# Will this change to a Trainium2 kernel pass its check?

The kernel runs 3 model parts in a row (olmo, olmoed, whisper) on the 8 cores of one Trainium2 chip. It is written with Tile and Bass and kept as a source tree under src/, which a build step joins into one file. The check builds it, runs it in the instruction-level simulator with the race detector on, and compares the outputs with a reference. The source before the change passes.

## The change

~~~diff
--- a/src/olmo/config.py
+++ b/src/olmo/config.py
@@ -10,6 +10,6 @@
 GAP_FEED = 600
 GAP_SEND, GAP_SETTLE = 9500, 9500
 START = "first half"
-LIMITS = {"y_0": ("experts", 2)}
-SETTLE_LIMITS = {}
+LIMITS = {"y_0": ("attention 2", 0)}
+SETTLE_LIMITS = {"y2_0": ("attention 2", 2)}
 
--- a/src/olmoed/config.py
+++ b/src/olmoed/config.py
@@ -5,6 +5,6 @@
 LANE_BANKS = (6, 7)
 EXPERTS = 4
 GAP_SEND = 8000
-LIMITS = {}
+LIMITS = {"ss_2": ("attention 2", 4), "mix_2": ("attention 2", 5), "h": ("experts", 0)}
 GAP = 600
 
--- a/src/olmoed/plan.py
+++ b/src/olmoed/plan.py
@@ -6,8 +6,8 @@
     out = {"qk": stream.k_tiles([w["w_q"], w["w_k"]]), "v": stream.k_tiles(w["w_v"]), "o": stream.k_tiles(w["w_o"])}
     stream.mark("attention 2")
     return out
-def expert_blocks(stream, w, count):
-    loads = [[stream.k_tiles(w[k][e]) for k in EXPERTS] for e in range(count)]
+def expert_blocks(stream, w, experts):
+    loads = {e: [stream.k_tiles(w[k][e]) for k in EXPERTS] for e in experts}
     stream.mark("experts")
-    return [lambda e=e, i=i: Block(*loads[e], WIDTH * i, 2 * i, i == 1) for e in range(count) for i in range(2)]
+    return [lambda e=e, i=i: Block(*loads[e], WIDTH * i, 2 * i, i == 1) for e in experts for i in range(2)]
 
--- a/src/olmoed/stages.py
+++ b/src/olmoed/stages.py
@@ -31,9 +31,9 @@
 class Block:
     def __init__(self, arena, lane, stream, w, vec):
         self.arena, self.lane, self.vec = arena, lane, vec
-        self.weights = plan.attention_weights(stream, w)
-    def ask_experts(self, stream, w):
-        self.blocks = plan.expert_blocks(stream, w, config.EXPERTS)
+        self.weights, self.blocks = plan.attention_weights(stream, w), []
+    def ask_experts(self, stream, w, experts):
+        self.blocks = [*self.blocks, *plan.expert_blocks(stream, w, experts)]
     def parts(self):
         lane = self.lane
         return dict(zip(("ss_2", "mix_2"), parts(lane, ("mix_all_2",)))) | {"h": own_part(lane, "h_all_2", 1)}
--- a/src/schedule.py
+++ b/src/schedule.py
@@ -40,7 +40,11 @@
         blocks = olmo_plan.glu_blocks(stream, w1)
         block = olmoed.Block(arena, lane(0, olmoed_config.LANE_BANKS, olmoed_config.LIMITS), stream, w2, vec)
         memory = whisper_memory.Memory(arena, stream, w3, vec)
-        block.ask_experts(stream, w2)
+        block.ask_experts(stream, w2, range(3))
+        last = whisper.Block(arena, lane(1, whisper_config.BANKS, whisper_config.LIMITS), stream, w3, vec3)
+        last.ask_first()
+        block.ask_experts(stream, w2, [3])
+        last.ask_rest()
         stream.allow("start", -2)
         x_nat.append(olmo.load_x(arena, w1, 1))
         stream.allow("start", -1)
@@ -72,8 +76,6 @@
         finish(feed_b)
         memory.banks = whisper_config.LATE_BANKS
         stores = [olmo.store(arena, t, g, outs[0], (6, 7)) for g, t in enumerate((a, b))]
-        last = whisper.Block(arena, lane(1, whisper_config.BANKS, {}), stream, w3, vec3)
-        last.load()
         def open_last():
             line.open(block.late_parts() | last.first_parts())
             yield 300, 0
--- a/src/whisper/block.py
+++ b/src/whisper/block.py
@@ -10,14 +10,16 @@
     def __init__(self, arena, lane, stream, w, vec):
         self.arena, self.lane, self.nc, self.stream, self.w = arena, lane, arena.nc, stream, w
         self.vec = lambda k: vec[f"whisper_{k}"]
-    def load(self):
+    def ask_first(self):
         s, w = self.stream, self.w
-        at = plan.own_columns(self.nc.sync)
+        self.at = plan.own_columns(self.nc.sync)
         self.wt = {k: s.k_tiles(w[f"w_{k}"]) for k in ("q", "k", "v")}
-        self.wt["o"] = plan.self_out(s, w["w_o"], at)
+        self.wt["o"] = plan.self_out(s, w["w_o"], self.at)
+    def ask_rest(self):
+        s, w = self.stream, self.w
         self.slot = s.scratch([P, 16, 256])
         self.wt["cq"] = s.k_tiles(w["w_cq"])
-        self.wt["co"] = plan.cross_out(s, w["w_co"], at)
+        self.wt["co"] = plan.cross_out(s, w["w_co"], self.at)
         self.wt |= {k: s.k_tiles(w[f"w_{k}"]) for k in ("up", "down")}
         s.mark("end")
     def prepare(self):
@@ -42,7 +44,6 @@
         self.send(name, x)
     def enter(self, mine):
         self.input = self.send("x", mine)
-        self.stream.allow("end")
         self.own = self.arena.sb("own_3", [P, 2, c.T], F32)
         self.nc.vector.tensor_copy(self.own[:], mine[:, :, : c.T])
         yield 300, 3000
--- a/src/whisper/config.py
+++ b/src/whisper/config.py
@@ -2,6 +2,7 @@
 SCALE = 0.125
 T = 96
 D = 1280
+LIMITS = {"x": ("end", 0)}
 KT = 10
 OWNERS = 5
 HEADS = 5
~~~

## Review

The diff moves the requests of whisper.Block weights forward in src/schedule.py and adds LIMITS tuples passed to lane(). This look reads the hunk's surroundings: which order do the stream requests, marks and allow calls take, and what does lane() do with its limits?

~~~text
$ cat -n src/schedule.py | sed -n '1,80p'
1	from src.common.arena import Arena, Lane
2	from src.common.consts import ENGINES, P
3	from src.common.order import chain, finish, weave
4	from src.common.rope import tables
5	from src.common.stream import Stream
6	from src.common.transpose import to_natural
7	from src.common.vectors import Vectors, load_all
8	from src.olmo import config as olmo_config
9	from src.olmo import plan as olmo_plan
10	from src.olmo import stages as olmo
11	from src.olmoed import config as olmoed_config
12	from src.olmoed import stages as olmoed
13	from src.whisper import block as whisper
14	from src.whisper import config as whisper_config
15	from src.whisper import memory as whisper_memory
16	from src.whisper import plan as whisper_plan
17	ORDERED = {ENGINES.PE, ENGINES.Activation, ENGINES.DVE, ENGINES.Pool, ENGINES.SP}
18	def load_rope(arena, w1, w2):
19	    raw = [arena.sb(n, [P, 3, 64]) for n in ("cos_raw", "sin_raw")]
20	    gains = arena.sb("gain_rows", [1, 2, 512])
21	    loads = []
22	    for i, (w, part) in enumerate(((w1, slice(0, 2)), (w2, slice(2, 3)))):
23	        loads += [(t[:, part, :], w[k].rearrange("(g p) e -> p g e", p=P)) for k, t in zip(("cos", "sin"), raw)]
24	        loads += [(gains[:, i, 256 * j : 256 * (j + 1)], w[k].unsqueeze(0)) for j, k in enumerate(("g_qn", "g_kn"))]
25	    load_all(arena.tc, arena.nc.scalar, loads, [*raw, gains], "rope")
26	    return lambda i: tables(arena, i, 5, gains[:, i // 2, :], *(t[:, i, :] for t in raw))
27	def run(tc, ins, outs):
28	    nc = tc.nc
29	    layers = {n: {k.removeprefix(n + "_"): v for k, v in ins.items() if k.startswith(n + "_")} for n in ("olmo", "olmoed", "whisper")}
30	    w1, w2, w3 = layers.values()
31	    with tc.manual_schedule(engines=ORDERED):
32	        arena = Arena(tc)
33	        stream, vec, vec3 = Stream(arena), Vectors(arena, 1), Vectors(arena, 2)
34	        pid = nc.vector.partition_id()
35	        x_nat = [olmo.load_x(arena, w1, 0)]
36	        table = load_rope(arena, w1, w2)
37	        lane = lambda i, banks, limits: Lane(arena, i, banks, stream, limits)
38	        weights = olmo_plan.attention_weights(stream, w1)
39	        stream.mark("start")
40	        blocks = olmo_plan.glu_blocks(stream, w1)
41	        block = olmoed.Block(arena, lane(0, olmoed_config.LANE_BANKS, olmoed_config.LIMITS), stream, w2, vec)
42	        memory = whisper_memory.Memory(arena, stream, w3, vec)
43	        block.ask_experts(stream, w2)
44	        stream.allow("start", -2)
45	        x_nat.append(olmo.load_x(arena, w1, 1))
46	        stream.allow("start", -1)
47	        for name, src in (("olmo_g_a2", w1["g_a2"]), ("olmo_g_m2", w1["g_m2"]), ("olmoed_g_a", w2["g_a"]), ("olmoed_g_m", w2["g_m"]), ("whisper_b_ck", w3["b_ck"])):
48	            vec.add(name, src)
49	        gates = arena.sb("gates", [P, olmoed_config.EXPERTS])
50	        vec.load(nc.sync, [(gates, w2["gates"]), (memory.bias, w3["b_cv"].partition_broadcast(P))])
51	        stream.allow(olmo_config.START)
52	        values, made = [arena.sb(f"values_{i}", [P, 256]) for i in range(3)], []
53	        def aside():
54	            vec.flip(5)
55	            made.append(table(2))
56	            yield 300, 0
57	        first = olmo.Layer(arena, lane(0, olmo_config.LANE_BANKS, olmo_config.LIMITS), vec)
58	        line = arena.line
59	        line.open(first.parts())
60	        finish(first.attend(x_nat, weights, [lambda: table(0), lambda: table(1)], values[:2], aside()))
61	        a, b = (olmo.TokenTile(first, g) for g in range(2))
62	        def open_next():
63	            line.open(a.parts(lanes[0]) | block.parts() | b.parts(lanes[1]))
64	            yield 300, 0
65	        lanes = [lane(i, olmo_config.SETTLE_BANKS, c) for i, c in enumerate((olmo_config.SETTLE_LIMITS, {}))]
66	        lanes = [lane(i, olmo_config.SETTLE_BANKS, c) for i, c in enumerate((olmo_config.SETTLE_LIMITS, {}))]
67	        feed = a.feed(blocks, olmo_config.GAP_FEED)
68	        finish(weave(feed, chain(first.attend_second(), open_next())))
69	        feed_b, fill = b.feed(blocks, 0), memory.fill()
70	        side = weave(chain(a.send(lanes[0]), a.settle(lanes[0])), chain(feed_b, fill))
71	        rest = weave(block.attend(a.x, made[0], values[2:], pid), side)
72	        finish(feed_b)
73	        memory.banks = whisper_config.LATE_BANKS
74	        stores = [olmo.store(arena, t, g, outs[0], (6, 7)) for g, t in enumerate((a, b))]
75	        last = whisper.Block(arena, lane(1, whisper_config.BANKS, {}), stream, w3, vec3)
76	        last.load()
77	        def open_last():
78	            line.open(block.late_parts() | last.first_parts())
79	            yield 300, 0
80	        side = chain(b.send(lanes[1]), rest, b.settle(lanes[1]), open_last(), *stores)
~~~

Lines 35-80 show that last was built at line 75, after finish(feed_b), and that lanes receive the limits through Lane at line 37. The lines do not show what allow and a limit do. Stream, imported at line 5, decides it: how are requests placed, held back and issued?

~~~text
$ cat -n src/common/stream.py | sed -n '1,80p'
1	from collections import deque
2	from concourse import mybir
3	from src.common.layout import SLOT_BYTES, SLOTS
4	SLOT = SLOT_BYTES // 2
5	ROW = 512
6	class Weights:
7	    def __init__(self, stream, uses):
8	        self.stream, self.views, self.uses = stream, [], uses
9	    def __getitem__(self, k):
10	        while k >= len(self.views):
11	            self.stream.start()
12	        return self.views[k]
13	    def done(self):
14	        self.uses -= 1
15	        self.stream.pump()
16	class Stream:
17	    def __init__(self, arena):
18	        self.arena, self.nc, self.tc = arena, arena.nc, arena.tc
19	        self.next, self.owner = 0, [None] * SLOTS
20	        self.queue, self.gate, self.started, self.limit, self.marks = deque(), None, 0, 0, {}
21	        self.loaded = [self.tc.alloc_semaphore(f"loaded{i}") for i in range(SLOTS)]
22	    def free(self):
23	        owner = self.owner[self.next % SLOTS]
24	        return owner is None or owner.uses <= 0
25	    def pump(self):
26	        while self.queue and self.started < self.limit and self.free():
27	            self.start()
28	    def start(self):
29	        self.started += 1
30	        self.queue.popleft()()
31	    def mark(self, name):
32	        self.marks[name] = self.started + len(self.queue)
33	    def allow(self, mark, more=0, behind=None):
34	        self.limit, self.gate = max(self.limit, self.marks[mark] + more), behind
35	        self.pump()
36	    def take(self, weights):
37	        i = self.next % SLOTS
38	        self.next += 1
39	        assert self.owner[i] is None or self.owner[i].uses <= 0, f"slot {i} is taken before its last reader (load {self.next}, {self.owner[i].uses} uses left)"
40	        self.owner[i] = weights
41	        return i, self.arena.slot(i)
42	    def load(self, weights, pieces):
43	        i, slot = self.take(weights)
44	        with self.tc.tile_critical(name=f"load{self.next}", done={(self.loaded[i], 16 * len(pieces)): [slot[:]]}) as section:
45	            for view, src in pieces:
46	                self.nc.sync.dma_start(out=view(slot), in_=src).then_inc(self.loaded[i], 16)
47	        if self.gate is not None:
48	            info = mybir.DependencyInfo(mybir.DependencyClass.Sync, mybir.DependencyReason.DATA)
49	            self.tc.add_manual_dep(section, self.gate.ins.name, info, reason="the stream pauses for an exchange")
50	            self.gate = None
51	        return slot
52	    def scratch(self, shape):
53	        out = Weights(self, 1)
54	        view = lambda t: t[:, : shape[1] * shape[2]].rearrange("p (a b) -> p a b", a=shape[1])
55	        self.queue.append(lambda: out.views.append(view(self.take(out)[1])))
56	        return out
57	    def k_tiles(self, ws, cols=None, first=0, count=None, uses=1, width=None):
58	        ws = ws if isinstance(ws, list) else [ws]
59	        count = count or ws[0].shape[0] // 128
60	        cols = cols or slice(0, width or ws[0].shape[1])
61	        width = cols.stop - cols.start
62	        total = width * len(ws)
63	        out, per_slot = Weights(self, uses), SLOT // total
64	        def start(j, n):
65	            pieces = []
66	            for i, w in enumerate(ws):
67	                for c in range(0, width, ROW if width > 2 * ROW else width):
68	                    e = min(c + ROW, width) if width > 2 * ROW else width
69	                    src = w[first + 128 * j : first + 128 * (j + n), cols.start + c : cols.start + e].rearrange("(j p) c -> p j c", p=128)
70	                    view = lambda t, a=i * width + c, b=i * width + e: t[:, : n * total].rearrange("p (j c) -> p j c", j=n)[:, :, a:b]
71	                    pieces.append((view, src))
72	            slot = self.load(out, pieces)
73	            out.views += [slot[:, k * total : (k + 1) * total] for k in range(n)]
74	        for j in range(0, count, per_slot):
75	            self.queue.append(lambda j=j: start(j, min(per_slot, count - j)))
76	        return out
~~~

Lines 3-37 of src/schedule.py build Arena and Lane objects from src/common/arena.py, with the limits passed on. The lines read there do not show where the memory is placed. This look asks: where do tiles and lane banks lie, and how does Lane use limits?

~~~text
$ cat -n src/common/arena.py | sed -n '1,80p'
1	from contextlib import ExitStack
2	from math import prod
3	import concourse.bass as bass
4	from src.common.consts import AXIS_X, BF16, F32, P, Consts
5	from src.common.exchange import Line
6	from src.common.layout import SLOT_BYTES, SLOTS, build_plan
7	BANK_BYTES = 2048
8	SIZES = {BF16: 2, F32: 4}
9	class Arena:
10	    def __init__(self, tc):
11	        self.tc, self.nc = tc, tc.nc
12	        self.plan, self.ring_at = build_plan()
13	        self.stack = ExitStack()
14	        self.sbuf = self.stack.enter_context(tc.tile_pool(name="sbuf", bufs=1))
15	        self.psum = self.stack.enter_context(tc.tile_pool(name="psum", bufs=1, space=bass.MemoryType.PSUM))
16	        self.made, self.line = 0, Line(tc)
17	        self.consts = Consts(self)
18	    def _tile(self, pool, name, shape, dtype, offset):
19	        self.made += 1
20	        name = f"{name.replace('.', '_l')}_{self.made}"
21	        return pool.tile(shape, dtype, name=name, tag=name, offset=offset)
22	    def sb(self, name, shape, dtype=BF16):
23	        at, size = self.plan[name]
24	        assert prod(shape[1:]) * SIZES[dtype] <= size, (name, shape)
25	        return self._tile(self.sbuf, name, shape, dtype, at)
26	    def slot(self, i):
27	        assert i < SLOTS
28	        return self._tile(self.sbuf, f"slot{i}", [P, SLOT_BYTES // 2], BF16, self.ring_at + i * SLOT_BYTES)
29	    def bank(self, n, shape, dtype=F32, banks=1):
30	        assert prod(shape[1:]) * SIZES[dtype] <= banks * BANK_BYTES, shape
31	        return self._tile(self.psum, f"bank{n}", shape, dtype, n * BANK_BYTES)
32	    def close(self):
33	        self.stack.close()
34	class Lane:
35	    def __init__(self, arena, index, banks, stream, limits):
36	        self.arena, self.tc, self.nc, self.consts = arena, arena.tc, arena.nc, arena.consts
37	        self.index, self.banks, self.axis = index, dict(zip("UV", banks)), AXIS_X
38	        self.stream, self.limits = stream, limits
39	    def sb(self, name, shape, dtype=BF16):
40	        return self.arena.sb(f"{name}.{self.index}", shape, dtype)
41	    def bank(self, which, shape, dtype=F32):
42	        return self.arena.bank(self.banks[which], shape, dtype)
43	    @property
44	    def phase(self):
45	        return self.arena.line.phase
46	    def close(self, name):
47	        tile = self.phase[name]
48	        self.phase.close(name)
49	        if name in self.limits:
50	            probe = self.arena.sb("probe", [1, 1], F32)
51	            inst = self.nc.gpsimd.tensor_copy(probe[:], first(tile))
52	            self.stream.allow(*self.limits[name], behind=inst)
53	def first(tile):
54	    ap = tile[:1]
55	    while len(ap.shape) > 2:
56	        ap = ap[:, 0]
57	    return ap[:, :1]
~~~

Stream is a first-in first-out ring: load takes slot next modulo SLOTS and asserts at line 39 that its owner has no uses left, and a limit gates the next load behind a gpsimd probe (arena.py lines 49-52). Line, imported in arena.py line 5, owns the phases: what does close wait for?

~~~text
$ cat -n src/common/exchange.py | sed -n '1,80p'
1	from src.common.consts import GROUPS
2	ROWS = "R p f -> S p R f"
3	ON_ROWS = "R p f -> S (R p) f"
4	SPREAD = "R t S c -> S t R c"
5	class Phase:
6	    def __init__(self, tc, parts):
7	        self.parts, self.incs, self.left = parts, dict.fromkeys(parts, 0), set(parts)
8	        outs = [t[:] for tiles in parts.values() for t in tiles]
9	        self.context = tc.collective(replica_groups=GROUPS, shared_outs=outs, sems=len(parts))
10	        self.handle = self.context.__enter__()
11	        self.sems = dict(zip(parts, self.handle.sems))
12	    def __getitem__(self, name):
13	        return self.parts[name][0]
14	    def gather(self, name, mine, pattern, i=0):
15	        self.incs[name] += self.handle.remote_dma_broadcast_einops(self.parts[name][i][:], mine, remote_sem=self.sems[name], repeat=pattern)
16	    def spread(self, name, mine, pattern, rows):
17	        self.incs[name] += self.handle.remote_dma_broadcast_einops(self[name][:rows], mine, remote_sem=self.sems[name], rearrange=pattern)
18	    def close(self, name):
19	        self.handle.wait_inc(self.sems[name], self.incs[name], acquire=[t[:] for t in self.parts[name]])
20	        self.left.remove(name)
21	        if not self.left:
22	            self.context.__exit__(None, None, None)
23	class Line:
24	    def __init__(self, tc):
25	        self.tc, self.phase = tc, None
26	    def open(self, parts):
27	        assert self.phase is None or not self.phase.left, f"still open: {self.phase.left}"
28	        self.phase = Phase(self.tc, parts)
~~~

arena.py lines 45-52 probe the phase tile of the named close on gpsimd. The diff adds the limit x at mark end and removes allow from enter in src/whisper/block.py, which those lines do not show. This look asks: where is x closed in that block, in which order are weights used, and when is the scratch slot released?

~~~text
$ cat -n src/whisper/block.py | sed -n '1,80p'
1	from src.common.consts import F32, P
2	from src.whisper import config as c
3	from src.whisper import plan
4	from src.whisper.cross import cross_attention, merge, merge_part
5	from src.whisper.ffn import feed, finish, parts, split_own
6	from src.whisper.norm import layer_norm, own_part, send_own
7	from src.whisper.project import accumulate, add_own
8	from src.whisper.selfattn import heads_part, project_heads, self_attention
9	class Block:
10	    def __init__(self, arena, lane, stream, w, vec):
11	        self.arena, self.lane, self.nc, self.stream, self.w = arena, lane, arena.nc, stream, w
12	        self.vec = lambda k: vec[f"whisper_{k}"]
13	    def load(self):
14	        s, w = self.stream, self.w
15	        at = plan.own_columns(self.nc.sync)
16	        self.wt = {k: s.k_tiles(w[f"w_{k}"]) for k in ("q", "k", "v")}
17	        self.wt["o"] = plan.self_out(s, w["w_o"], at)
18	        self.slot = s.scratch([P, 16, 256])
19	        self.wt["cq"] = s.k_tiles(w["w_cq"])
20	        self.wt["co"] = plan.cross_out(s, w["w_co"], at)
21	        self.wt |= {k: s.k_tiles(w[f"w_{k}"]) for k in ("up", "down")}
22	        s.mark("end")
23	    def prepare(self):
24	        nc = self.nc
25	        self.bias_v = self.arena.sb("bias_v", [P, c.COLS])
26	        self.q_self, self.q_cross = (self.arena.sb(n, [P, c.HEADS, c.T]) for n in ("q_self", "q_cross"))
27	        nc.sync.dma_start(out=self.bias_v[:], in_=self.w["b_v"].partition_broadcast(P))
28	        for q in (self.q_self, self.q_cross):
29	            nc.gpsimd.memset(q[:], 0.0)
30	    def first_parts(self):
31	        return {"x": own_part(self.lane, "x4T", P, "sums_x")}
32	    def parts(self):
33	        arena, out = self.arena, {"heads": heads_part(self.arena), "merge": merge_part(self.arena)}
34	        return out | {k: own_part(self.lane, f"x_all_{k}", c.T, f"sums_{k}") for k in ("c", "m")} | parts(self.slot[0])
35	    def send(self, name, x):
36	        x, self.sums = send_own(self.lane, name, x)
37	        self.x = x[:, : c.KT, : c.T]
38	        return x
39	    def send_own(self, name):
40	        x = self.lane.sb("x", [P, 2, c.T])
41	        self.nc.vector.tensor_copy(x[:], self.own[:])
42	        self.send(name, x)
43	    def enter(self, mine):
44	        self.input = self.send("x", mine)
45	        self.stream.allow("end")
46	        self.own = self.arena.sb("own_3", [P, 2, c.T], F32)
47	        self.nc.vector.tensor_copy(self.own[:], mine[:, :, : c.T])
48	        yield 300, 3000
49	    def attend(self):
50	        lane, nc, v = self.lane, self.nc, self.vec
51	        h = layer_norm(lane, self.x, self.sums, v("g_a"), v("b_a"))
52	        yield 300, 2400
53	        heads = yield from self_attention(lane, h, self.wt, {"q": v("b_q"), "k": v("b_k")}, self.bias_v, self.q_self, (0, 1, 2, 3, 7))
54	        y = yield from project_heads(lane, heads, self.wt["o"])
55	        for k in ("q", "k", "v"):
56	            self.wt[k].done()
57	        add_own(nc, self.own, y, v("b_o"))
58	        self.send_own("c")
59	        yield 1500, 3000
60	    def cross(self, memory):
61	        lane, v = self.lane, self.vec
62	        h = layer_norm(lane, self.x, self.sums, v("g_c"), v("b_c"))
63	        yield 300, 2400
64	        partial = yield from cross_attention(lane, h, self.wt["cq"], v("b_cq"), self.q_cross, memory)
65	        mixed = yield from merge(lane, partial)
66	        y = lane.bank("U", [P, 2, c.T])
67	        accumulate(self.nc, y, [(self.wt["co"][k], mixed[:, k, :]) for k in range(c.KT)])
68	        self.wt["co"].done()
69	        add_own(self.nc, self.own, y, v("b_co"))
70	        self.send_own("m")
71	        yield 2000, 3000
72	    def feed(self, out):
73	        lane, v = self.lane, self.vec
74	        h = layer_norm(lane, self.x, self.sums, v("g_m"), v("b_m"))
75	        terms = split_own(lane, self.own, v("b_down"))
76	        yield 300, 2400
77	        every = yield from feed(lane, h, self.wt, v("b_up"))
78	        finish(lane, every, terms, out)
~~~

The stream order in stream.py lines 26-41 follows the request order, which the diff changes for the experts of olmoed. The lines read so far do not show that class. This look asks: in src/olmoed/stages.py, when are expert weights taken and released, and where are ss_2, mix_2 and h closed?

~~~text
$ cat -n src/olmoed/stages.py | sed -n '1,80p'
1	import concourse.bass as bass
2	from src.common.consts import ACT, ALU, CORES, F32, P
3	from src.common.glu import glu
4	from src.common.heads import Heads, parts
5	from src.common.norms import inverse_root, own_part, send_own
6	from src.common.reduce import partials_part, send_partials, sum_received
7	from src.olmoed import config, plan
8	def scaled_input(arena, x, gain):
9	    h = arena.sb("hT_2", [P, 16, P])
10	    for k in range(16):
11	        arena.nc.scalar.mul(h[:, k, :], x[:, k, :], gain[:, k : k + 1])
12	    return h
13	def input_factor(lane, x):
14	    nc, c = lane.nc, lane.consts
15	    total = lane.bank("V", [1, P])
16	    for k in range(0, 16, 4):
17	        sq = lane.sb(("sq_a", "sq_b")[k // 4 % 2], [P, 4, P])
18	        nc.scalar.activation(sq[:], x[:, k : k + 4, :], ACT.Square)
19	        for i in range(4):
20	            nc.tensor.matmul(total[:], c.ones[:, :1], sq[:, i, :], start=k + i == 0, stop=k + i == 15)
21	    row = lane.sb("row_0", [1, P], F32)
22	    nc.scalar.copy(row[:], total[:])
23	    yield 1100, 600
24	    return token_factor(lane, row[:], c.ones32[:1, :1])
25	def token_factor(lane, rows, ones):
26	    column = lane.bank("V", [P, 1])
27	    lane.nc.tensor.matmul(column[:], rows, ones, start=True, stop=True)
28	    r = lane.sb("r", [P, 1], F32)
29	    inverse_root(lane, r[:], column[:], 2048, config.EPS)
30	    return r[:]
31	class Block:
32	    def __init__(self, arena, lane, stream, w, vec):
33	        self.arena, self.lane, self.vec = arena, lane, vec
34	        self.weights = plan.attention_weights(stream, w)
35	    def ask_experts(self, stream, w):
36	        self.blocks = plan.expert_blocks(stream, w, config.EXPERTS)
37	    def parts(self):
38	        lane = self.lane
39	        return dict(zip(("ss_2", "mix_2"), parts(lane, ("mix_all_2",)))) | {"h": own_part(lane, "h_all_2", 1)}
40	    def late_parts(self):
41	        return {"sum_2": partials_part(self.arena, "rs_in_2")}
42	    def attend(self, x, table, values, pid):
43	        arena, lane, nc, vec = self.arena, self.lane, self.lane.nc, self.vec
44	        h, kT = scaled_input(arena, x, vec["olmoed_g_a"]), arena.sb("kT_2", [P, 2, P])
45	        heads = Heads(lane, config.HEADS, [lambda: table], kT, values)
46	        (mix,) = yield from heads.run(h, self.weights, ("ss_2", "mix_2"), input_factor(lane, x))
47	        y = heads.out_project(0, mix, self.weights["o"])
48	        self.own = own = arena.sb("own", [P, 2, P], F32)
49	        nc.vector.tensor_tensor(own[:], x[:, bass.ds(pid * 2, 2), :], y[:], op=ALU.add)
50	        h = lane.sb("yg_0", [P, 2, P])
51	        for m in range(2):
52	            nc.vector.tensor_scalar(h[:, m, :], own[:, m, :], vec["olmoed_g_m"][:, m : m + 1], None, op0=ALU.mult)
53	        self.h, self.rows = send_own(lane, "h", h, own[:])
54	        yield 3500, config.GAP_SEND
55	    def experts(self, gates):
56	        arena, lane = self.arena, self.lane
57	        r = token_factor(lane, self.rows[:], lane.consts.ones32[:CORES, :1])
58	        factor = lane.sb("factor", [P, config.EXPERTS], F32)
59	        lane.nc.vector.tensor_scalar(factor[:], gates[:], r, None, op0=ALU.mult)
60	        self.accs = []
61	        yield from glu(arena, self.h, self.blocks, self.accs, r, lambda u: factor[:, u // 2 : u // 2 + 1], gap=config.GAP)
62	    def send(self):
63	        lane = self.lane
64	        self.received = send_partials(lane, "sum_2", self.accs, self.arena.sb("rs_out_2", [P, CORES, 256]))
65	        yield 0, 3500
66	    def settle(self):
67	        y = sum_received(self.lane, self.received)
68	        mine = self.arena.sb("own_out", [P, 2, P])
69	        self.lane.nc.vector.tensor_tensor(mine[:], self.own[:], y[:], op=ALU.add)
70	        return mine
~~~

x is sent and closed through send_own in enter, cq and the scratch slot have no release in the block, and stages.py line 61 feeds the experts to glu. Those lines do not show ring capacity or the probe's bytes. This look asks: which lines place slots and probe, call done or allow, mark, and request stream weights?

~~~text
$ grep -rnE 'SLOTS|SLOT_BYTES|"probe"|\.done\(|\.allow\(|\.mark\(|k_tiles|\.scratch\(|LIMITS|uses|probe|rs_out_2|\bring' src
src/olmoed/stages.py:64:        self.received = send_partials(lane, "sum_2", self.accs, self.arena.sb("rs_out_2", [P, CORES, 256]))
src/olmoed/config.py:8:LIMITS = {}
src/olmoed/plan.py:6:    out = {"qk": stream.k_tiles([w["w_q"], w["w_k"]]), "v": stream.k_tiles(w["w_v"]), "o": stream.k_tiles(w["w_o"])}
src/olmoed/plan.py:7:    stream.mark("attention 2")
src/olmoed/plan.py:10:    loads = [[stream.k_tiles(w[k][e]) for k in EXPERTS] for e in range(count)]
src/olmoed/plan.py:11:    stream.mark("experts")
src/whisper/selfattn.py:58:    wo.done()
src/whisper/cross.py:11:    wq.done()
src/whisper/plan.py:18:    return stream.k_tiles(w)
src/whisper/plan.py:28:    return stream.k_tiles(w[:, bass.ds(at, 256)], width=256)
src/whisper/plan.py:30:    return [stream.k_tiles(mem, None, 384 * s, 3) for s in range(2)]
src/whisper/memory.py:13:        self.parts = [stream.scratch([P, c.KT // 2, c.FRAMES]) for _ in range(2)]
src/whisper/memory.py:14:        self.wck, self.wcv = (stream.k_tiles(w[k]) for k in ("w_ck", "w_cv"))
src/whisper/memory.py:29:                w.done()
src/whisper/memory.py:40:        wck.done()
src/whisper/memory.py:48:        wcv.done()
src/whisper/memory.py:50:            p.done()
src/whisper/block.py:16:        self.wt = {k: s.k_tiles(w[f"w_{k}"]) for k in ("q", "k", "v")}
src/whisper/block.py:18:        self.slot = s.scratch([P, 16, 256])
src/whisper/block.py:19:        self.wt["cq"] = s.k_tiles(w["w_cq"])
src/whisper/block.py:21:        self.wt |= {k: s.k_tiles(w[f"w_{k}"]) for k in ("up", "down")}
src/whisper/block.py:22:        s.mark("end")
src/whisper/block.py:45:        self.stream.allow("end")
src/whisper/block.py:56:            self.wt[k].done()
src/whisper/block.py:68:        self.wt["co"].done()
src/whisper/ffn.py:13:    w.done()
src/whisper/ffn.py:27:    w["down"].done()
src/schedule.py:39:        stream.mark("start")
src/schedule.py:41:        block = olmoed.Block(arena, lane(0, olmoed_config.LANE_BANKS, olmoed_config.LIMITS), stream, w2, vec)
src/schedule.py:44:        stream.allow("start", -2)
src/schedule.py:46:        stream.allow("start", -1)
src/schedule.py:51:        stream.allow(olmo_config.START)
src/schedule.py:57:        first = olmo.Layer(arena, lane(0, olmo_config.LANE_BANKS, olmo_config.LIMITS), vec)
src/schedule.py:65:        lanes = [lane(i, olmo_config.SETTLE_BANKS, c) for i, c in enumerate((olmo_config.SETTLE_LIMITS, {}))]
src/schedule.py:66:        lanes = [lane(i, olmo_config.SETTLE_BANKS, c) for i, c in enumerate((olmo_config.SETTLE_LIMITS, {}))]
src/common/arena.py:6:from src.common.layout import SLOT_BYTES, SLOTS, build_plan
src/common/arena.py:12:        self.plan, self.ring_at = build_plan()
src/common/arena.py:27:        assert i < SLOTS
src/common/arena.py:28:        return self._tile(self.sbuf, f"slot{i}", [P, SLOT_BYTES // 2], BF16, self.ring_at + i * SLOT_BYTES)
src/common/arena.py:50:            probe = self.arena.sb("probe", [1, 1], F32)
(70 lines in all)
~~~

The list is cut at 40 of 70 lines; it shows releases in memory.py lines 29-50, selfattn.py line 58, cross.py line 11 and ffn.py lines 13 and 27, but not the slot count or the probe's place. This look asks: what do the layout lines give for slots, probe, ring and the tiles of the last block?

~~~text
$ grep -rnE 'SLOT|probe|ring|own_3|bias_v|q_self|x4T|"x|y2_0|y_0|mix_all|h_all|ss_|END|def |return|"kT_2|rs_' src/common/layout.py
2:SLOT_BYTES = 8192
3:SLOTS = 16
4:FIXED = [("ident", 256), ("mask", 256), ("ones", 256), ("ones32", 512), ("ident32", 512), ("scalars", 32), ("probe", 32), ("pick_2", 32), ("pick_4", 32)]
7:FIXED += [("kT_1", 1024), ("kT_2", 512)] + [(f"values_{i}", 512) for i in range(3)] + [("own", 1024), ("own_out", 512), ("gates", 32)]
15:        ROT + [("ss_rows", 512)],
21:        [("cross_0", 1536), ("cross_1", 1536), ("cross_2", 1536), ("crossT_0", 1152), ("crossT_1", 1152), ("partial", 704)],
25:        [("heads", 576), ("x", 384), ("squares", 768), ("sums", 768), ("share", 512), ("mean", 384), ("var", 384), ("inv", 384), ("hid_T", 960), ("high", 384), ("low", 384), ("nat", 512)],
30:    [("ss_all", 512), ("rows_0", 512), ("rows_1", 512), ("ss", 32), ("factors", 32), ("scales", 32), ("top", 32), ("r", 32), ("factor", 32)],
35:    ["x_nat_0", "mix_all_0", "rs_in_0", "rs_out_2", "nat_2", "rs_out_3"],
36:    ["x_nat_1", "mix_all_1", "y2_all_0", "rs_in_2"],
37:    ["y_all_0", "mix_all_2", "nat_0"],
38:    ["y_all_1", "h_all_2"],
39:    ["rs_in_1", "nat_1"],
41:    [["xT_1"]],
43:    ["rs_out_0", "hT_2", "rs_out_1", "x4T"],
46:    1: [("mix_all_3", 4608), ("x_all_c", 3072), ("x_all_m", 3072), ("partials", 5440), ("sums_c", 768), ("sums_m", 768)],
47:    6: [("bias_v", 640), ("q_self", 960), ("q_cross", 960), ("own_3", 768), ("ln_t", 1920), ("ln_h", 1920), ("vec_rows_2", 256)],
50:def build_plan():
52:    def put(entries, at, suffix=""):
56:        return at
67:    return plan, at
~~~

The earlier grep points to memory.py lines 13-50 for two scratch requests and their releases, in the ring ahead of the experts. It does not show the order of use. This look asks: between which steps are those slots held, and does a release precede a last read?

~~~text
$ cat -n src/whisper/memory.py | sed -n '1,70p'
1	from src.common.consts import ALU, P
2	from src.common.transpose import flip, tiles_of
3	from src.whisper import config as c
4	from src.whisper.plan import frames
5	TILES = c.FRAMES // P
6	class Memory:
7	    def __init__(self, arena, stream, w, vec):
8	        self.arena, self.nc, self.stream, self.vec, self.turn = arena, arena.nc, stream, vec, 0
9	        self.kT = arena.sb("mem_kT", [P, 3, c.FRAMES])
10	        self.v = arena.sb("mem_v", [P, TILES, c.HEADS, 64])
11	        self.bias, self.banks = arena.sb("bias_cv.1", [P, c.COLS]), c.MEMORY_BANKS
12	        self.frames = frames(stream, w["mem"])
13	        self.parts = [stream.scratch([P, c.KT // 2, c.FRAMES]) for _ in range(2)]
14	        self.wck, self.wcv = (stream.k_tiles(w[k]) for k in ("w_ck", "w_cv"))
15	    def bank(self):
16	        self.turn += 1
17	        return self.banks[self.turn % 2]
18	    def fill(self):
19	        arena, nc, half, mem, wck, wcv = self.arena, self.nc, c.KT // 2, self.frames, self.wck, self.wcv
20	        bias_k, bias_v = self.vec["whisper_b_ck"], self.bias
21	        parts = [p[0] for p in self.parts]
22	        for rt in range(TILES):
23	            w = mem[rt // 3]
24	            for i, part in enumerate(parts):
25	                copy = nc.scalar.copy if (rt + i) % 2 else nc.vector.tensor_copy
26	                flip(arena, self.bank(), tiles_of(w[rt % 3], i * half, half), part[:, :, rt * P : (rt + 1) * P], copy)
27	                yield 400, 0
28	            if rt % 3 == 2:
29	                w.done()
30	        memT = lambda k: parts[k // half][:, k % half, :]
31	        for i, (a, m) in enumerate(c.PARTS):
32	            for r, n in ((0, 512), (512, 256)):
33	                out = arena.bank(self.bank(), [P, n])
34	                for k in range(c.KT):
35	                    nc.tensor.matmul(out[:m], wck[k][:, a : a + m], memT(k)[:, r : r + n], start=k == 0, stop=k == c.KT - 1)
36	                    if k == c.KT // 2 and n == 512:
37	                        yield 1300, 0
38	                nc.vector.tensor_scalar(self.kT[:m, i, r : r + n], out[:m], bias_k[:m, i : i + 1], None, op0=ALU.add)
39	                yield 1300, 0
40	        wck.done()
41	        for rt in range(TILES):
42	            out = arena.bank(self.bank(), [P, c.COLS])
43	            for k in range(c.KT):
44	                nc.tensor.matmul(out[:], memT(k)[:, rt * P : (rt + 1) * P], wcv[k], start=k == 0, stop=k == c.KT - 1)
45	            wide = lambda t: t.rearrange("p (h e) -> p h e", h=c.HEADS)
46	            nc.vector.tensor_tensor(self.v[:, rt], wide(out[:]), wide(bias_v[:]), op=ALU.add)
47	            yield 1700, 0
48	        wcv.done()
49	        for p in self.parts:
50	            p.done()
~~~

layout.py lines 2-4 give 16 slots of 8192 bytes and a fixed probe of 32 bytes; memory.py releases after the last reads at lines 29, 40, 48 and 50. Line 78 of schedule.py opens a phase with last.first_parts(); what follows line 80 is unread. When do experts, enter and parts, which takes slot[0], run?

~~~text
$ cat -n src/schedule.py | sed -n '74,120p'
74	        stores = [olmo.store(arena, t, g, outs[0], (6, 7)) for g, t in enumerate((a, b))]
75	        last = whisper.Block(arena, lane(1, whisper_config.BANKS, {}), stream, w3, vec3)
76	        last.load()
77	        def open_last():
78	            line.open(block.late_parts() | last.first_parts())
79	            yield 300, 0
80	        side = chain(b.send(lanes[1]), rest, b.settle(lanes[1]), open_last(), *stores)
81	        finish(weave(block.experts(gates), side))
82	        whisper_plan.add_vectors(vec3, w3, whisper_plan.own_columns(nc.sync))
83	        vec3.load(nc.sync)
84	        last.prepare()
85	        finish(block.send())
86	        vec3.flip(0)
87	        mine = block.settle()
88	        nat = arena.sb("nat_2", [P, 2048])
89	        finish(last.enter(mine))
90	        line.open(last.parts())
91	        finish(weave(last.attend(), to_natural(arena, (4, 5), last.input, nat)))
92	        nc.scalar.dma_start(out=outs[1], in_=nat[:])
93	        finish(chain(last.cross(memory), last.feed(outs[2])))
94	        arena.close()
~~~

block.py line 66 and stages.py line 61 leave open how wide each stream request is. This look asks: in src, which lines set WIDTH, the columns and registers of the last layer, and the glu release?

~~~text
$ grep -rnE 'WIDTH|(expert|w_gate|w_up|w_down|w_q|w_o|w_co|"mem).*[0-9]{3}|own_columns|^(COLS|START|LIMITS|SETTLE_LIMITS|EXPERTS|PARTS|FRAMES)|def glu|def (self_out|cross_out)|partition_id|snap|release|uses=|\.done|close\("?(h|x|name|y)' src
src/olmoed/config.py:6:EXPERTS = 4
src/olmoed/config.py:8:LIMITS = {}
src/olmoed/plan.py:1:from src.common.glu import WIDTH, Block
src/olmoed/plan.py:3:EXPERTS = ("w_gate", "w_up", "w_down")
src/olmoed/plan.py:12:    return [lambda e=e, i=i: Block(*loads[e], WIDTH * i, 2 * i, i == 1) for e in range(count) for i in range(2)]
src/whisper/selfattn.py:53:    lane.close("heads")
src/whisper/selfattn.py:58:    wo.done()
src/whisper/norm.py:18:    lane.close(name)
src/whisper/cross.py:11:    wq.done()
src/whisper/config.py:9:FRAMES = 768
src/whisper/config.py:10:COLS = 320
src/whisper/config.py:14:PARTS = ((0, 128), (128, 128), (256, 64))
src/whisper/plan.py:10:def own_columns(queue):
src/whisper/plan.py:11:    return (queue.partition_id() % c.OWNERS) * 256
src/whisper/plan.py:19:def self_out(stream, w, at):
src/whisper/plan.py:27:def cross_out(stream, w, at):
src/whisper/memory.py:29:                w.done()
src/whisper/memory.py:40:        wck.done()
src/whisper/memory.py:48:        wcv.done()
src/whisper/memory.py:50:            p.done()
src/whisper/block.py:15:        at = plan.own_columns(self.nc.sync)
src/whisper/block.py:56:            self.wt[k].done()
src/whisper/block.py:68:        self.wt["co"].done()
src/whisper/ffn.py:13:    w.done()
src/whisper/ffn.py:27:    w["down"].done()
src/schedule.py:34:        pid = nc.vector.partition_id()
src/schedule.py:82:        whisper_plan.add_vectors(vec3, w3, whisper_plan.own_columns(nc.sync))
src/common/reduce.py:11:    lane.close(name)
src/common/arena.py:48:        self.phase.close(name)
src/common/stream.py:57:    def k_tiles(self, ws, cols=None, first=0, count=None, uses=1, width=None):
src/common/layout.py:5:FIXED += [("vec_1", 128), ("vec_2", 352), ("mem_kT", 4608), ("mem_v", 3840), ("sums_x", 768)]
src/common/glu.py:3:WIDTH = 256
src/common/glu.py:9:        self.cols, self.row, self.last = slice(col, col + WIDTH), row, last
src/common/glu.py:11:    nc, (gate, up) = arena.nc, (bank[:, :WIDTH], bank[:, WIDTH:])
src/common/glu.py:12:    x, s, pre = (arena.sb(n, [P, WIDTH], F32) for n in ("clamped", "sig", "pre"))
src/common/glu.py:13:    hid = arena.sb("hid", [P, WIDTH])
src/common/glu.py:27:def glu(arena, hT, blocks, out, r=None, factors=None, gap=0):
src/common/glu.py:32:        w, part = (state[u]["w"].gate, bank[:, :WIDTH]) if which == 0 else (state[u]["w"].up, bank[:, WIDTH:])
src/common/glu.py:36:            w.done()
src/common/glu.py:49:            w.down.done()
(54 lines in all)
~~~

Lines 81-91 show experts, enter, last.parts and last.attend in that order; the grep gives WIDTH 256 and releases at glu.py lines 36 and 49, without their context. This look asks: how do the glu lines request and release weights, and which tiles are gathered before a close?

~~~text
$ grep -rnE 'state\[|state =|\.done\(|\.last|\.gather\(|\.spread\(|def (parts|own_part|send_own|glu)|lane\.close|return \[.*sb\(|"ss_all"|bank, which|for (u|step|which).* in ' src/common
src/common/reduce.py:4:    return [arena.sb(page, [P, CORES, 256])]
src/common/reduce.py:10:    x.spread(name, mine[:tokens], SPREAD, tokens)
src/common/reduce.py:11:    lane.close(name)
src/common/layout.py:30:    [("ss_all", 512), ("rows_0", 512), ("rows_1", 512), ("ss", 32), ("factors", 32), ("scales", 32), ("top", 32), ("r", 32), ("factor", 32)],
src/common/glu.py:9:        self.cols, self.row, self.last = slice(col, col + WIDTH), row, last
src/common/glu.py:27:def glu(arena, hT, blocks, out, r=None, factors=None, gap=0):
src/common/glu.py:28:    nc, accs, state = arena.nc, [], {}
src/common/glu.py:31:        bank = state[u]["bank"]
src/common/glu.py:32:        w, part = (state[u]["w"].gate, bank[:, :WIDTH]) if which == 0 else (state[u]["w"].up, bank[:, WIDTH:])
src/common/glu.py:34:            nc.tensor.matmul(part, hT[:, k, :], w[k][:, state[u]["w"].cols], start=k == 0, stop=k == 15)
src/common/glu.py:35:        if state[u]["w"].last:
src/common/glu.py:36:            w.done()
src/common/glu.py:38:        hid, hidT = state[u]["hid"], arena.sb(f"hidT_{u % 2}", [P, 2, P])
src/common/glu.py:40:        state[u]["hidT"] = hidT
src/common/glu.py:44:        w, hidT = state[u]["w"], state[u]["hidT"]
src/common/glu.py:48:        if w.last:
src/common/glu.py:49:            w.down.done()
src/common/glu.py:50:        del state[u]
src/common/glu.py:51:    for u in range(count + 2):
src/common/glu.py:53:            state[u] = {"w": blocks[u](), "bank": arena.bank(WORK[u % 2], [P, 2 * WIDTH])}
src/common/glu.py:54:            for which in range(2):
src/common/glu.py:63:            state[u]["hid"] = hidden(arena, state[u]["bank"], r, factors and factors(u))
src/common/heads.py:17:    w.done()
src/common/heads.py:18:def parts(lane, pages):
src/common/heads.py:19:    return [[lane.sb("ss_all", [CORES * 2 * len(pages), P], F32)]] + [[lane.arena.sb(p, [P, CORES, 2 * P])] for p in pages]
src/common/heads.py:54:        phase.gather(ss, mine[:], ON_ROWS)
src/common/heads.py:55:        lane.close(ss)
src/common/heads.py:117:        x.gather(name, mixT[:].rearrange("p h t -> p (h t)"), ROWS)
src/common/heads.py:118:        lane.close(name)
src/common/heads.py:125:        wo.done()
src/common/norms.py:17:def own_part(lane, page, row):
src/common/norms.py:18:    return [lane.arena.sb(page, [P, CORES, 2 * P]), lane.sb(f"rows_{row}", [CORES, P], F32)]
src/common/norms.py:19:def send_own(lane, name, own, squares, tile=0):
src/common/norms.py:21:    x.gather(name, own[:].rearrange("p m t -> p (m t)"), ROWS)
src/common/norms.py:22:    x.gather(name, square_row(lane, squares, tile)[:], ON_ROWS, 1)
src/common/norms.py:23:    lane.close(name)
~~~

The last look showed that glu releases gate and up after the second half's matmuls (lines 34-36) and down at line 49 in a pipeline of count + 2 steps, and that ss_2, mix_2 and h are gathered before close. Expert shapes, selfattn.py, ffn.py and the uses of the dynamic column in plan.py stay partly unread. Does the changed kernel pass the check?

## Verdict

1. The change puts whisper q, k, v, o ahead of expert 3 in the ring and alters when requests may start.
2. Ring overwrite: layout.py has 16 slots; stream.py line 39 asserts a released owner. Assuming six loads per expert (likely, shapes unread), count from expert 0: q, k, v, o are 18-21 and expert 3 is 22-27. Sixteen back are 2-5 and 6-11, experts 0 and 1. glu.py lines 36, 49 and 51 release expert 1 by step 5, before block 6 asks for expert 3.
3. Scratch follows at 28 over expert 2, and slot[0] is asked at schedule.py line 90, after experts finish at line 81. cq, co, up and down reach likely 34, over q, which block.py lines 55-56 release before feed.
4. Limits: allow takes a maximum, and stream.py lines 9-11 start a request on demand, so a low limit cannot starve a reader.
5. Gates: arena.py lines 48-52 emit the gpsimd probe after the close. A load's dependency on the probe runs backwards in program order, so no cycle. The probe has its own 32 bytes (layout.py line 4). heads.py lines 54-55, 117-118 and norms.py lines 21-23 gather before close; y2_0 likely does the like.
6. Open: the early register of own_columns on sync, y2_0 and the exact shapes. The ring weighs most and comes out safe.

Forecast: passes.

## The check

~~~text
tile_stack_olmo_olmoed_whisper.py: 30 modules, 1374 lines
Relative error of output 0 in the simulator: 5.906e-03
Relative error of output 1 in the simulator: 6.335e-03
Relative error of output 2 in the simulator: 7.385e-03
1 passed
~~~

## What the pass rests on

The verdict came out as a pass; the ring arithmetic rested on widths taken as likely. The whisper plan is used by block.py lines 13-21 for the own columns and the o and co requests; q, k, v, cq, up and down are requested there by k_tiles directly. How many loads does each of those requests have by these lines?

~~~text
$ cat -n src/whisper/plan.py | sed -n '1,45p'
1	import concourse.bass as bass
2	from src.common.consts import P
3	from src.common.stream import Weights
4	from src.whisper import config as c
5	SHARED_COLUMNS = ("w_q", "w_k", "w_v", "w_cq", "w_ck", "w_cv")
6	SHARED_VECTORS = ("b_q", "b_k", "b_v", "b_cq", "b_ck", "b_cv")
7	COLUMNS, VECTORS, ROWS = ("w_up",), ("b_up",), ("w_down",)
8	WHOLE_VECTORS = ("g_a", "b_a", "g_c", "b_c", "g_m", "b_m")
9	OWN_VECTORS = ("b_o", "b_co", "b_down")
10	def own_columns(queue):
11	    return (queue.partition_id() % c.OWNERS) * 256
12	def add_vectors(vec, w, at):
13	    for k in WHOLE_VECTORS + ("b_q", "b_k", "b_cq", "b_up"):
14	        vec.add(f"whisper_{k}", w[k])
15	    for k in OWN_VECTORS:
16	        vec.add(f"whisper_{k}", w[k][bass.ds(at, 256)])
17	def head_columns(stream, w):
18	    return stream.k_tiles(w)
19	def self_out(stream, w, at):
20	    out = Weights(stream, 1)
21	    src = w.rearrange("(g r) c -> r g c", g=c.GROUPS)[:, :, bass.ds(at, 256)]
22	    view = lambda t: t[:, : 12 * 256].rearrange("p (i g c) -> p i g c", i=3, g=c.GROUPS)
23	    def start():
24	        out.views.append(view(stream.load(out, [(lambda t, i=i, n=n: view(t)[:n, i], src[a : a + n]) for i, (a, n) in enumerate(c.PARTS)])))
25	    stream.queue.append(start)
26	    return out
27	def cross_out(stream, w, at):
28	    return stream.k_tiles(w[:, bass.ds(at, 256)], width=256)
29	def frames(stream, mem):
30	    return [stream.k_tiles(mem, None, 384 * s, 3) for s in range(2)]
~~~

glu.py lines 5-10 and 44-50 hold the Block with rows and columns, and the down part that the expert loads feed; the earlier grep printed fragments. Which columns and rows of an expert are read, and so how many slots does an expert occupy at 4096 elements each?

~~~text
$ cat -n src/common/glu.py | sed -n '1,68p'
1	from src.common.consts import ACT, ALU, F32, P
2	from src.common.transpose import flip
3	WIDTH = 256
4	ACCS, WORK = (0, 1, 2, 3), (4, 5)
5	FLOOR = -40.0
6	class Block:
7	    def __init__(self, gate, up, down, col, row, last):
8	        self.gate, self.up, self.down = gate, up, down
9	        self.cols, self.row, self.last = slice(col, col + WIDTH), row, last
10	def hidden(arena, bank, r, factor):
11	    nc, (gate, up) = arena.nc, (bank[:, :WIDTH], bank[:, WIDTH:])
12	    x, s, pre = (arena.sb(n, [P, WIDTH], F32) for n in ("clamped", "sig", "pre"))
13	    hid = arena.sb("hid", [P, WIDTH])
14	    if r is None:
15	        nc.vector.tensor_scalar(x[:], gate, FLOOR, None, op0=ALU.max)
16	    else:
17	        nc.vector.tensor_scalar(x[:], gate, r, FLOOR, op0=ALU.mult, op1=ALU.max)
18	    nc.scalar.activation(s[:], x[:], ACT.Exp, scale=-1.0)
19	    nc.scalar.activation(s[:], s[:], ACT.Ln, bias=arena.consts.eps(1.0))
20	    nc.scalar.activation(s[:], s[:], ACT.Exp, scale=-1.0)
21	    nc.vector.tensor_tensor(pre[:], x[:], s[:], op=ALU.mult)
22	    if factor is None:
23	        nc.vector.tensor_tensor(hid[:], up, pre[:], op=ALU.mult)
24	    else:
25	        nc.vector.scalar_tensor_tensor(hid[:], up, factor, pre[:], op0=ALU.mult, op1=ALU.mult)
26	    return hid
27	def glu(arena, hT, blocks, out, r=None, factors=None, gap=0):
28	    nc, accs, state = arena.nc, [], {}
29	    count = len(blocks)
30	    def multiply(u, which):
31	        bank = state[u]["bank"]
32	        w, part = (state[u]["w"].gate, bank[:, :WIDTH]) if which == 0 else (state[u]["w"].up, bank[:, WIDTH:])
33	        for k in range(16):
34	            nc.tensor.matmul(part, hT[:, k, :], w[k][:, state[u]["w"].cols], start=k == 0, stop=k == 15)
35	        if state[u]["w"].last:
36	            w.done()
37	    def turn(u):
38	        hid, hidT = state[u]["hid"], arena.sb(f"hidT_{u % 2}", [P, 2, P])
39	        flip(arena, WORK[u % 2], [hid[:, j * P : (j + 1) * P] for j in range(2)], hidT[:], nc.scalar.copy)
40	        state[u]["hidT"] = hidT
41	    def down(u):
42	        if u == 0:
43	            accs.extend(arena.bank(n, [P, 512]) for n in ACCS)
44	        w, hidT = state[u]["w"], state[u]["hidT"]
45	        for j in range(2):
46	            for n in range(4):
47	                nc.tensor.matmul(accs[n][:], hidT[:, j, :], w.down[w.row + j][:, n * 512 : (n + 1) * 512], start=u == j == 0, stop=u == count - 1 and j == 1)
48	        if w.last:
49	            w.down.done()
50	        del state[u]
51	    for u in range(count + 2):
52	        if u < count:
53	            state[u] = {"w": blocks[u](), "bank": arena.bank(WORK[u % 2], [P, 2 * WIDTH])}
54	            for which in range(2):
55	                multiply(u, which)
56	                yield 2100, gap
57	        if 1 <= u <= count:
58	            turn(u - 1)
59	        if u >= 2:
60	            down(u - 2)
61	            yield 2100, gap
62	        if u < count:
63	            state[u]["hid"] = hidden(arena, state[u]["bank"], r, factors and factors(u))
64	    out.extend(accs)
~~~

block.py lines 72-78 pass up and down to the feed of src/whisper/ffn.py, and cross.py was only seen in a grep. How many rows and columns do up and down have in the matmuls of these lines, and when are they released?

~~~text
$ cat -n src/whisper/ffn.py | sed -n '1,45p'
1	from src.common.consts import ACT, ALU, CORES, P
2	from src.common.exchange import ROWS
3	from src.common.reduce import send_partials
4	from src.whisper import config as c
5	HID = 5
6	def parts(slot):
7	    return {"sum_3": [slot[:, :CORES, :]], "out": [slot[: c.T, CORES:, :]]}
8	def hidden(lane, h, w, bias):
9	    nc, out = lane.nc, lane.arena.bank(4, [P, HID, c.T])
10	    for f in range(HID):
11	        for k in range(c.KT):
12	            nc.tensor.matmul(out[:, f, :], w[k][:, f * P : (f + 1) * P], h[:, k, :], start=k == 0, stop=k == c.KT - 1)
13	    w.done()
14	    hid = lane.sb("hid_T", [P, HID, c.T])
15	    for f in range(HID):
16	        nc.scalar.activation(hid[:, f, :], out[:, f, :], ACT.Gelu_apprx_tanh, bias=bias[:, f : f + 1])
17	    return hid
18	def feed(lane, h, w, bias):
19	    nc, arena = lane.nc, lane.arena
20	    mine = arena.sb("rs_out_3", [P, CORES, 256])
21	    nc.gpsimd.memset(mine[: c.T, c.OWNERS :, :], 0.0)
22	    hid = hidden(lane, h, w["up"], bias)
23	    accs = [arena.bank(n, [c.T, width]) for n, width in enumerate((512, 512, 256))]
24	    for f in range(HID):
25	        for n, a in enumerate(accs):
26	            nc.tensor.matmul(a[:], hid[:, f, :], w["down"][f][:, n * 512 : n * 512 + a.shape[1]], start=f == 0, stop=f == HID - 1)
27	    w["down"].done()
28	    every = send_partials(lane, "sum_3", accs, mine, c.T)
29	    yield 5000, 3500
30	    return every
31	def split_own(lane, own, bias):
32	    nc = lane.nc
33	    high, low = (lane.sb(n, [P, 2, c.T]) for n in ("high", "low"))
34	    for m in range(2):
35	        nc.vector.tensor_scalar(own[:, m, :], own[:, m, :], bias[:, m : m + 1], None, op0=ALU.add)
36	    nc.vector.tensor_copy(high[:], own[:])
37	    nc.vector.tensor_tensor(low[:], own[:], high[:], op=ALU.subtract)
38	    return high, low
39	def finish(lane, every, terms, out):
40	    nc, T, ident = lane.nc, c.T, lane.consts.ident
41	    x = lane.phase
42	    y = lane.bank("U", [T, 256])
43	    for r in range(CORES):
44	        nc.tensor.matmul(y[:], ident[:T, :T], every[:T, r, :], start=r == 0, stop=False)
45	    for m in range(2):
~~~

plan.py, glu.py and ffn.py, with COLS 320 and KT 10 of src/whisper/config.py, fit the assumed widths: q, k, v, o, scratch, cq and co take one slot each, up and down two each, and an expert six. In the version that passed, expert 3 stands before the scratch slot and the later requests. Does the build refuse the kernel when expert 3 is requested after them?

The place of expert 3 in the ring puts its loads over those of expert 1, which are released before block 6. Counted from expert 0, q, k, v, o stand at 18-21 and expert 3 at 22-27. With ask_rest first, seven more slots (scratch, cq, co, two up, two down) move expert 3 to 29-34. In glu, block 6 then asks for the second up load at 32 while load 16, the first down load of expert 2, is unreleased: down of block 5 runs in step 7. The assertion of stream.py line 39 should stop the build.

~~~diff
--- a/src/schedule.py
+++ b/src/schedule.py
@@ -43,8 +43,8 @@
         block.ask_experts(stream, w2, range(3))
         last = whisper.Block(arena, lane(1, whisper_config.BANKS, whisper_config.LIMITS), stream, w3, vec3)
         last.ask_first()
+        last.ask_rest()
         block.ask_experts(stream, w2, [3])
-        last.ask_rest()
         stream.allow("start", -2)
         x_nat.append(olmo.load_x(arena, w1, 1))
         stream.allow("start", -1)
~~~

The build should be refused by the AssertionError of src/common/stream.py line 39, slot taken before its last reader with 1 use left, likely reached from glu.py line 34 in block 6; the simulator should not start.

~~~text
tile_stack_olmo_olmoed_whisper.py: 30 modules, 1374 lines
src/main.py:18: in tile_stack_olmo_olmoed_whisper_kernel
src/schedule.py:83: in schedule__run
src/common/order.py:3: in common_order__weave
src/olmoed/stages.py:61: in experts
src/common/glu.py:55: in common_glu__glu
src/common/glu.py:34: in multiply
src/common/stream.py:11: in __getitem__
src/common/stream.py:30: in start
src/common/stream.py:75: in <lambda>
src/common/stream.py:72: in start
src/common/stream.py:43: in load
src/common/stream.py:39: in take
E   AssertionError: slot 10 is taken before its last reader (load 59, 1 uses left)
1 failed
~~~

## Why

The change passes with expert 3 requested after whisper q, k, v and o, but before the scratch slot and the later weights. In src/common/stream.py, `take` hands out 16 slots in turn and asserts that a previous owner has no uses left. By the count above, expert 3 then reuses the slots of expert 1, released by step 5 of glu. With `last.ask_rest()` moved ahead, the second up load of expert 3 falls on the first down load of expert 2, released in step 7, while block 6 asks in step 6. That build bears this out: slot 10, load 59, 1 use left. The runs do not isolate the new limits, their probes or the early `own_columns` call. In these runs, the request order held where each load found its slot unused or released, and failed where a load on demand came before the release.

Read before the verdict: src/schedule.py:1-80, src/common/stream.py:1-80, src/common/arena.py:1-80, src/common/exchange.py:1-80, src/whisper/block.py:1-80, src/olmoed/stages.py:1-80, src/whisper/memory.py:1-70, src/schedule.py:74-120.
